# Will this change to a Trainium2 kernel pass its check?

The kernel runs 3 model parts in a row (mamba780, stable3, mt5d) on the 8 cores of one Trainium2 chip. It is written with Tile and Bass and kept as a source tree under src/, which a build step joins into one file. The check builds it, runs it in the instruction-level simulator with the race detector on, and compares the outputs with a reference. The source before the change passes.

## The change

~~~diff
--- a/src/common/clock.py
+++ b/src/common/clock.py
@@ -1,10 +1,11 @@
 from src.common.arena import BF16
 COLUMNS = 256
-def warm(g, bank, count):
+def warm(g, bank, count, behind=None):
     k, out = g.consts, g.arena.bank(bank)[:, :COLUMNS]
-    for _ in range(count):
+    if behind is not None:
+        g.nc.tensor.matmul(out, k.ident[:], behind[:, 0, :128].unsqueeze(1).to_broadcast([128, 2, 128]), start=True, stop=True)
+    for _ in range(count - 1):
         g.nc.tensor.matmul(out, k.ident[:], k.ones32[:].bitcast(BF16), start=True, stop=True)
-    if count:
-        g.pe.up(g.nc.tensor.matmul(out, k.ident[:], k.ones32[:].bitcast(BF16), start=True, stop=True))
-        g.finished(k.ident, k.ones32, g.arena.pairs[bank // 2])
+    g.pe.up(g.nc.tensor.matmul(out, k.ident[:], k.ones32[:].bitcast(BF16), start=True, stop=True))
+    g.finished(k.ident, k.ones32, g.arena.pairs[bank // 2], *(() if behind is None else (behind,)))
 
--- a/src/mamba780/norm.py
+++ b/src/mamba780/norm.py
@@ -1,5 +1,6 @@
 from concourse import mybir
 from src.common.arena import BF16
+from src.common.clock import warm
 from src.mamba780 import config as c
 Act, Alu = mybir.ActivationFunctionType, mybir.AluOpType
 def norm(g, p, at):
@@ -16,6 +17,7 @@
             nc.vector.wait_ge(*at.early)
         gain = p.g_a[:, 6 * half:6 * half + 6].unsqueeze(2).to_broadcast([128, 6, 128])
         at.xt = dve.up(nc.vector.tensor_tensor(p.xt[:, 6 * half:6 * half + 6, :], ps[:, :768].rearrange("p (k t) -> p k t", k=6), gain, Alu.mult))
+    warm(g, 5, 6)
     nc.scalar.wait_ge(*at.x)
     squares = act.up(nc.scalar.activation(p.junk[:], p.x[:], Act.Square, accum_out=p.ssq[:]))
     nc.scalar.wait_ge(pool.sem, at.ready["ident"])
--- a/src/schedule.py
+++ b/src/schedule.py
@@ -24,14 +24,14 @@
     with g.section("mamba in"):
         at.x = g.stream.vectors("m_x", nc.scalar, [(m.x, m.x[:], ins["mamba780_x"][:, :])])
         at.early = g.stream.vectors("m_early", nc.scalar, m_load.early(m, ins))
+        at.rows = g.stream.vectors("rows", nc.scalar, g.vectors.loads)
         at.pid = nc.sync.partition_id()
+        at.late = g.stream.vectors("m_late", nc.sync, m_load.late(m, ins, at.pid))
         at.w_pair = g.stream.vectors("m_pair", nc.sync, m_load.pair(m, ins))
         m_load.gate(g, m, ins, at)
-        at.late = g.stream.vectors("m_late", nc.sync, m_load.late(m, ins, at.pid))
-        at.rows = g.stream.vectors("rows", nc.sync, g.vectors.loads)
         m_load.weights(g, m, ins, at, at.pid)
         s_load.cache(g, s.k, ins["stable3_k_past"], range(1))
-        g.stream.vectors("s_vectors", nc.sync, s_load.vectors(s, ins))
+        s_vectors = g.stream.vectors("s_vectors", nc.sync, s_load.vectors(s, ins))
         s_load.cache(g, s.k, ins["stable3_k_past"], range(1, 12))
         s_load.projections(g, s, ins)
         switch(g, LOG_EXP)
@@ -39,9 +39,11 @@
         at.cleared = links.clear(g, m)
         queries.clear(g, s)
         masks.masks(g, s, at)
+        s_norm.constants(g, s, s_vectors)
         conv.diagonals(g, m, at, range(3, 5), at.early, 7)
         m_norm.norm(g, m, at)
         decay.steps(g, m, at)
+        warm(g, 5, 4)
         switch(g, EXP_TANH)
         conv.diagonals(g, m, at, range(0, 3), at.late, 6)
         at.pair = conv.conv(g, m, at, m.w_pair, at.w_pair, (3, 2), (4, 5))
@@ -51,8 +53,11 @@
         links.links(g, m, at)
         conv.skips(g, m, at)
         at.val = conv.conv(g, m, at, m.w_val, at.w_val, (0, 3), (6, 7))
+        warm(g, 5, 5)
         links.weighted(g, m, at)
+        warm(g, 5, 3)
         mix.mix(g, m, at)
+        warm(g, 5, 3)
         mix.parts(g, m, at)
         switch(g, LOG_EXP)
     x.deal(m.every[:].bitcast(INT32), m.mine[:].bitcast(INT32), "R p S c -> S p R c")
@@ -69,7 +74,9 @@
     with g.section("attention"):
         own = s_load.residual(g, s, m.y0, nc.gpsimd.partition_id())
         s_norm.stats(g, s, at, m.y0)
+        warm(g, 2, 14, m.y0)
         s_norm.norm(g, s, at, m.y0)
+        warm(g, 2, 4)
         project.project(g, s, at)
         v_loads = s_load.cache(g, s.v, ins["stable3_v_past"], range(8))
         nc.sync.wait_ge(*own)
@@ -79,12 +86,12 @@
         t_load.heads(g, ins, at.pid, ("w_q", "w_k", "w_v"), (t.wq, t.wk, t.wv))
         s_load.rest_weights(g, s, ins, at.pid)
         values.clear(g, s, at)
-        project.turn(g, s, at, 0)
+        project.turn(g, s, at)
+        project.product(g, s, at)
         queries.queries(g, s, at)
         scores.scores(g, s, at, 0)
         scored = [at.scored]
-        project.turn(g, s, at, 1)
-        project.product(g, s, at)
+        project.spread(g, s, at)
         softmax.new_scores(g, s, at)
         scores.rows(g, s, at, 0, scored[0])
         scores.scores(g, s, at, 1)
--- a/src/stable3/norm.py
+++ b/src/stable3/norm.py
@@ -2,24 +2,31 @@
 from src.common.arena import BF16
 from src.stable3 import config as c
 Act, Alu, Axis = mybir.ActivationFunctionType, mybir.AluOpType, mybir.AxisListType
+def constants(g, p, ticket):
+    nc, pool = g.nc, g.pool
+    nc.gpsimd.wait_ge(*ticket)
+    pool.up(nc.gpsimd.tensor_scalar(p.turn[:, 1, :c.ROT], p.turn[:, 1, :c.ROT], -1.0, None, Alu.mult))
+    pool.up(nc.gpsimd.tensor_copy(p.gain[:], p.gb[:]))
+    g.finished(p.turn, p.gain, p.gb)
 def stats(g, p, at, y0):
     nc, k, act, dve, pool = g.nc, g.consts, g.act, g.dve, g.pool
     x = y0[:].rearrange("p r c -> p (r c)")
-    at.sin = pool.up(nc.gpsimd.tensor_scalar(p.turn[:, 1, :c.ROT], p.turn[:, 1, :c.ROT], -1.0, None, Alu.mult))
-    at.gain = pool.up(nc.gpsimd.tensor_copy(p.gain[:], p.gb[:]))
     sums = at.arrived = dve.up(nc.vector.tensor_reduce(p.sums[:], x.rearrange("p (i c) -> p i c", i=3), Axis.X, Alu.add))
     nc.vector.wait_ge(dve.sem, sums)
     mean = dve.up(nc.vector.scalar_tensor_tensor(p.sums[:], p.sums[:], 1.0, p.weights[:], Alu.mult, Alu.mult, accum_out=p.mean[:]))
-    nc.scalar.wait_ge(dve.sem, mean)
     for i, span in enumerate((slice(0, c.REPEAT), slice(c.REPEAT, c.INNER))):
-        squares = act.up(nc.scalar.activation(p.h[:, span], x[:, span], Act.Square, bias=p.mean[:], accum_out=p.sq[:, i:i + 1]))
+        squares = act.up(nc.scalar.activation(p.h[:, span], x[:, span], Act.Square, accum_out=p.sq[:, i:i + 1]))
+    nc.vector.wait_ge(dve.sem, mean)
+    square = dve.up(nc.vector.tensor_tensor(p.mean2[:], p.mean[:], p.mean[:], Alu.mult))
     nc.vector.wait_ge(act.sem, squares)
     var = dve.up(nc.vector.scalar_tensor_tensor(p.var[:], p.sq[:, 0:1], 2.0, p.sq[:, 1:2], Alu.mult, Alu.add))
+    nc.vector.wait_ge(dve.sem, var)
+    var = dve.up(nc.vector.scalar_tensor_tensor(p.var[:], p.var[:], 1.0 / c.D, p.mean2[:], Alu.mult, Alu.subtract))
     nc.scalar.wait_ge(dve.sem, var)
-    log = act.up(nc.scalar.activation(p.log[:], p.var[:], Act.Ln, scale=1.0 / c.D, bias=k.eps6[:]))
+    log = act.up(nc.scalar.activation(p.log[:], p.var[:], Act.Ln, bias=k.eps6[:]))
     nc.scalar.wait_ge(act.sem, log)
     at.rstd = act.up(nc.scalar.activation(p.rstd[:], p.log[:], Act.Exp, scale=-0.5))
-    g.finished(y0, p.sums, p.weights, p.mean, p.h, p.sq, p.var, p.log, p.rstd, p.turn, p.gain, p.gb, k.eps6)
+    g.finished(y0, p.sums, p.weights, p.mean, p.h, p.sq, p.var, p.mean2, p.log, p.rstd, k.eps6)
 def norm(g, p, at, y0):
     nc, k, pe, act, dve, pool = g.nc, g.consts, g.pe, g.act, g.dve, g.pool
     x = y0[:].rearrange("p r c -> p (r c)")
@@ -27,8 +34,6 @@
     for out, cols in ((slice(0, c.INNER), slice(0, c.INNER)), (slice(c.INNER, c.D), slice(0, c.REPEAT))):
         at.h = dve.up(nc.vector.tensor_scalar(p.h[:, out], x[:, cols], p.mean[:], p.rstd[:], Alu.add, Alu.mult))
     nc.tensor.wait_ge(dve.sem, at.h)
-    nc.vector.wait_ge(pool.sem, at.gain)
-    nc.scalar.wait_ge(pool.sem, at.gain)
     for bank, tiles in ((0, range(0, 6)), (1, range(6, 14)), (5, range(14, c.KT))):
         ps = g.arena.bank(bank, BF16)
         for i, kt in enumerate(tiles):
--- a/src/stable3/plan.py
+++ b/src/stable3/plan.py
@@ -15,9 +15,9 @@
         take(second, "every", [c.HEAD, 32 * c.B + 32], BF16)
         for name, shape, dtype in (
             ("gb", [128, 2, c.KT], BF16), ("gain", [128, 2, c.KT], F32), ("turn", [c.B, 2, 2 * c.ROT], BF16),
-            ("sums", [128, 3], F32), ("weights", [128, 3], F32), ("mean", [128, 1], F32), ("sq", [128, 2], F32), ("var", [128, 1], F32),
+            ("sums", [128, 3], F32), ("weights", [128, 3], F32), ("mean", [128, 1], F32), ("sq", [128, 2], F32), ("var", [128, 1], F32), ("mean2", [128, 1], F32),
             ("log", [128, 1], F32), ("rstd", [128, 1], F32),
-            ("ht", [128, c.KT, c.B], BF16), ("q", [c.B, c.HEADS, 2 * c.PAD + c.HEAD], BF16), ("k_new", [c.B, c.HEADS, c.HEAD], BF16), ("straight", [c.B, 2, c.HEADS, 2 * c.ROT], F32), ("swap", [c.B, 2, c.HEADS, 2, c.ROT], F32),
+            ("ht", [128, c.KT, c.B], BF16), ("q", [c.B, c.HEADS, 2 * c.PAD + c.HEAD], BF16), ("k_new", [c.B, c.HEADS, c.HEAD], BF16), ("straight", [c.B, 2, c.HEADS, 2 * c.ROT], F32), ("swap", [c.B, 2, c.HEADS, 2, c.ROT], F32), ("k_raw", [c.B, c.HEADS, c.HEAD], F32),
             ("v_new", [c.B, c.OWN], BF16), ("s_new", [c.B, c.HEADS], F32),
             ("new", [128, c.THIRDS], F32), ("top", [128, c.THIRDS], F32), ("shift_by", [128, c.THIRDS], F32), ("total", [128, c.THIRDS], F32),
             ("p_new", [128, c.THIRDS], F32), ("inverse", [128, c.THIRDS], F32),
--- a/src/stable3/project.py
+++ b/src/stable3/project.py
@@ -12,33 +12,39 @@
                                     start=kt == 0, stop=kt == c.KT - 1)
     at.qkv = pe.up(last)
     g.finished(p.ht, *p.w, *g.arena.pairs[1:3])
-def turn(g, p, at, i):
+def turn(g, p, at):
     nc, pe, act, dve = g.nc, g.pe, g.act, g.dve
-    ps = g.arena.bank(2 + i)[:c.B, :c.OWN].rearrange("p (h e) -> p h e", h=c.HEADS)
-    out = p.k_new[:] if i else p.q[:, :, c.PAD:c.PAD + c.HEAD]
+    nc.scalar.wait_ge(pe.sem, at.qkv)
+    at.k_raw = act.up(nc.scalar.copy(p.k_raw[:].rearrange("p h e -> p (h e)"), g.arena.bank(3)[:c.B, :c.OWN]))
+    act.up(nc.scalar.copy(p.v_new[:], g.arena.bank(4)[:c.B, :c.OWN]))
     nc.vector.wait_ge(pe.sem, at.qkv)
-    nc.vector.wait_ge(g.pool.sem, at.sin)
+    at.turned = rotate(g, p, nc.vector, dve, g.arena.bank(2)[:c.B, :c.OWN].rearrange("p (h e) -> p h e", h=c.HEADS), p.q[:, :, c.PAD:c.PAD + c.HEAD], 0)
+    g.finished(p.q, p.k_raw, p.v_new, p.turn, p.straight, p.swap, *g.arena.pairs[1:3])
+def rotate(g, p, engine, count, source, out, i):
     shape = [c.B, c.HEADS, 2 * c.ROT]
-    dve.up(nc.vector.tensor_tensor(p.straight[:, i], ps[:, :, :2 * c.ROT], p.turn[:, 0, :].unsqueeze(1).to_broadcast(shape), Alu.mult))
+    count.up(engine.tensor_tensor(p.straight[:, i], source[:, :, :2 * c.ROT], p.turn[:, 0, :].unsqueeze(1).to_broadcast(shape), Alu.mult))
     for s in range(2):
         sin = p.turn[:, 1, c.ROT * s:c.ROT * (s + 1)].unsqueeze(1).to_broadcast([c.B, c.HEADS, c.ROT])
-        crossed = dve.up(nc.vector.tensor_tensor(p.swap[:, i, :, s, :], ps[:, :, c.ROT * (1 - s):c.ROT * (2 - s)], sin, Alu.mult))
-    plain = dve.up(nc.vector.tensor_copy(out[:, :, 2 * c.ROT:], ps[:, :, 2 * c.ROT:]))
-    nc.vector.wait_ge(dve.sem, crossed)
-    at.turned = dve.up(nc.vector.tensor_tensor(out[:, :, :2 * c.ROT], p.straight[:, i], p.swap[:, i].rearrange("p h s r -> p h (s r)"), Alu.add))
-    g.finished(p.k_new if i else p.q, p.turn, p.straight, p.swap, g.arena.pairs[1])
+        crossed = count.up(engine.tensor_tensor(p.swap[:, i, :, s, :], source[:, :, c.ROT * (1 - s):c.ROT * (2 - s)], sin, Alu.mult))
+    count.up(engine.tensor_copy(out[:, :, 2 * c.ROT:], source[:, :, 2 * c.ROT:]))
+    engine.wait_ge(count.sem, crossed)
+    return count.up(engine.tensor_tensor(out[:, :, :2 * c.ROT], p.straight[:, i], p.swap[:, i].rearrange("p h s r -> p h (s r)"), Alu.add))
 def product(g, p, at):
-    nc, pe, act, dve = g.nc, g.pe, g.act, g.dve
-    nc.scalar.wait_ge(pe.sem, at.qkv)
-    act.up(nc.scalar.copy(p.v_new[:], g.arena.bank(4)[:c.B, :c.OWN]))
-    nc.vector.wait_ge(dve.sem, at.turned)
-    both = dve.up(nc.vector.tensor_tensor(p.product[:], p.q[:, :, c.PAD:c.PAD + c.HEAD], p.k_new[:], Alu.mult))
-    nc.vector.wait_ge(dve.sem, both)
+    nc, act, dve, pool = g.nc, g.act, g.dve, g.pool
+    nc.gpsimd.wait_ge(act.sem, at.k_raw)
+    turned = rotate(g, p, nc.gpsimd, pool, p.k_raw[:], p.k_new[:], 1)
+    nc.gpsimd.wait_ge(pool.sem, turned)
+    nc.gpsimd.wait_ge(dve.sem, at.turned)
+    at.product = pool.up(nc.gpsimd.tensor_tensor(p.product[:], p.q[:, :, c.PAD:c.PAD + c.HEAD], p.k_new[:], Alu.mult))
+    g.finished(p.q, p.k_raw, p.k_new, p.turn, p.straight, p.swap, p.product)
+def spread(g, p, at):
+    nc, dve = g.nc, g.dve
+    nc.vector.wait_ge(g.pool.sem, at.product)
     summed = dve.up(nc.vector.tensor_reduce(p.s_new[:], p.product[:], Axis.X, Alu.add))
     nc.vector.wait_ge(dve.sem, summed)
     shape = [c.B, 2, 16, 2]
     new = p.s_new[:].rearrange("p (a l) -> p a l", a=2).unsqueeze(2).to_broadcast(shape)
     for q in range(2):
         at.s_spread = dve.up(nc.vector.tensor_tensor(p.s_spread[:, q], p.by_seq[:, q].unsqueeze(1).unsqueeze(3).to_broadcast(shape), new, Alu.mult))
-    g.finished(p.v_new, p.q, p.k_new, p.product, p.s_new, p.s_spread, p.by_seq, g.arena.pairs[2])
+    g.finished(p.product, p.s_new, p.s_spread, p.by_seq)
 
--- a/src/stable3/scores.py
+++ b/src/stable3/scores.py
@@ -5,7 +5,7 @@
     for ready in at.qb.values():
         nc.tensor.wait_ge(*ready)
     if n == 1:
-        nc.tensor.wait_ge(dve.sem, at.turned)
+        nc.tensor.wait_ge(g.act.sem, at.k_raw)
     elif n == 2:
         nc.tensor.wait_ge(dve.sem, at.st[0])
     for i in range(c.IN_THIRD):
~~~

## Review

The change moves loads between queues, adds warm calls on banks 5 and 2, splits rotate off from turn, and alters how stable3 norm computes the variance. In what order does src/schedule.py issue the sections, and where do the new warm calls fall in that order?

~~~text
$ cat -n src/schedule.py | sed -n '1,80p'
1	from types import SimpleNamespace
2	from concourse import mybir
3	import concourse.bass as bass
4	from src.common import consts
5	from src.common.clock import warm
6	from src.common.tables import EXP_TANH, LOG_EXP, switch
7	from src.mamba780 import conv, decay, finish, gate, links, mix
8	from src.mamba780 import load as m_load
9	from src.mamba780 import norm as m_norm
10	from src.mt5d import add_out, cross_attention, forward, own_attention, prepare, source
11	from src.mt5d import load as t_load
12	from src.mt5d import norm as t_norm
13	from src.stable3 import config as sc
14	from src.stable3 import keys, masks, out, project, queries, scores, softmax, values
15	from src.stable3 import load as s_load
16	from src.stable3 import norm as s_norm
17	Engine = mybir.EngineType
18	ORDERED = {Engine.PE, Engine.Activation, Engine.DVE, Engine.Pool}
19	INT32 = mybir.dt.int32
20	def by_core(columns):
21	    return columns.rearrange("t (r c) -> t r c", r=8)
22	def mamba(g, m, s, t, at, x, ins, outs, turns):
23	    nc = g.nc
24	    with g.section("mamba in"):
25	        at.x = g.stream.vectors("m_x", nc.scalar, [(m.x, m.x[:], ins["mamba780_x"][:, :])])
26	        at.early = g.stream.vectors("m_early", nc.scalar, m_load.early(m, ins))
27	        at.pid = nc.sync.partition_id()
28	        at.w_pair = g.stream.vectors("m_pair", nc.sync, m_load.pair(m, ins))
29	        m_load.gate(g, m, ins, at)
30	        at.late = g.stream.vectors("m_late", nc.sync, m_load.late(m, ins, at.pid))
31	        at.rows = g.stream.vectors("rows", nc.sync, g.vectors.loads)
32	        m_load.weights(g, m, ins, at, at.pid)
33	        s_load.cache(g, s.k, ins["stable3_k_past"], range(1))
34	        g.stream.vectors("s_vectors", nc.sync, s_load.vectors(s, ins))
35	        s_load.cache(g, s.k, ins["stable3_k_past"], range(1, 12))
36	        s_load.projections(g, s, ins)
37	        switch(g, LOG_EXP)
38	        at.ready = consts.build(g)
39	        at.cleared = links.clear(g, m)
40	        queries.clear(g, s)
41	        masks.masks(g, s, at)
42	        conv.diagonals(g, m, at, range(3, 5), at.early, 7)
43	        m_norm.norm(g, m, at)
44	        decay.steps(g, m, at)
45	        switch(g, EXP_TANH)
46	        conv.diagonals(g, m, at, range(0, 3), at.late, 6)
47	        at.pair = conv.conv(g, m, at, m.w_pair, at.w_pair, (3, 2), (4, 5))
48	        decay.fade(g, m, at)
49	        at.vectors = g.vectors.turn(g, at.rows, 7)
50	        gate.gate(g, m, at)
51	        links.links(g, m, at)
52	        conv.skips(g, m, at)
53	        at.val = conv.conv(g, m, at, m.w_val, at.w_val, (0, 3), (6, 7))
54	        links.weighted(g, m, at)
55	        mix.mix(g, m, at)
56	        mix.parts(g, m, at)
57	        switch(g, LOG_EXP)
58	    x.deal(m.every[:].bitcast(INT32), m.mine[:].bitcast(INT32), "R p S c -> S p R c")
59	    with g.section("turn a"):
60	        turns.turn("ADADADADADADADAD")
61	    with g.section("mamba out"):
62	        finish.finish(g, m, at)
63	    x.gather(m.y0[:], m.y[:], "R p c -> S p R c")
64	    nc.gpsimd.dma_start(out=by_core(outs[0][:, :]), in_=m.y0[:])
65	    with g.section("turn b"):
66	        turns.turn("ADADADADADADAD")
67	def stable(g, m, s, t, at, x, ins, outs, turns):
68	    nc = g.nc
69	    with g.section("attention"):
70	        own = s_load.residual(g, s, m.y0, nc.gpsimd.partition_id())
71	        s_norm.stats(g, s, at, m.y0)
72	        s_norm.norm(g, s, at, m.y0)
73	        project.project(g, s, at)
74	        v_loads = s_load.cache(g, s.v, ins["stable3_v_past"], range(8))
75	        nc.sync.wait_ge(*own)
76	        nc.sync.wait_ge(g.pe.sem, at.h_read)
77	        v_loads += s_load.cache(g, s.v, ins["stable3_v_past"], range(8, 12))
78	        s_load.head_weights(g, s, ins, at.pid)
79	        t_load.heads(g, ins, at.pid, ("w_q", "w_k", "w_v"), (t.wq, t.wk, t.wv))
80	        s_load.rest_weights(g, s, ins, at.pid)
~~~

The printed schedule does not show where PSUM banks live. How does arena.py allocate PSUM banks and pairs?

~~~text
$ cat -n src/common/arena.py | sed -n '1,31p'
1	from concourse import mybir
2	from src.common import memory
3	BF16, F32 = mybir.dt.bfloat16, mybir.dt.float32
4	BYTES = {BF16: 2, F32: 4}
5	class Region:
6	    def __init__(self, arena, start, end):
7	        self.arena, self.start, self.end, self.at = arena, start, end, start
8	    def again(self, skip=0):
9	        return Region(self.arena, self.start + skip, self.end)
10	    def take(self, name, shape, dtype, owner=None):
11	        count = BYTES[dtype]
12	        for n in shape[1:]:
13	            count *= n
14	        at = (self.at + 31) // 32 * 32
15	        assert at + count <= self.end, f"{name}: {at + count - self.end} bytes too many"
16	        self.at = at + count
17	        tensor = self.arena.nc.alloc_sbuf_tensor_at(name, list(shape), dtype, offset=self.arena.base + at)
18	        if owner is not None:
19	            owner.append(tensor)
20	        return tensor
21	class Arena:
22	    def __init__(self, nc, stack):
23	        self.nc = nc
24	        slab = stack.enter_context(nc.sbuf_tensor("arena", [128, memory.SIZE], mybir.dt.uint8))
25	        self.base = nc.lookup_mloc(slab).addr
26	        for name, (start, end) in memory.SPANS.items():
27	            setattr(self, name, Region(self, start, end))
28	        self.pairs = [nc.alloc_psum_tensor(f"pair{i}", [128, 1024], F32) for i in range(4)]
29	    def bank(self, i, dtype=F32):
30	        span = self.pairs[i // 2][:, 512 * (i % 2):512 * (i % 2) + 512]
31	        return span if dtype is F32 else span.bitcast(dtype)
~~~

Where in mamba780/norm.py does warm on bank 5 fall, and what had PE waited for by then?

~~~text
$ cat -n src/mamba780/norm.py | sed -n '1,34p'
1	from concourse import mybir
2	from src.common.arena import BF16
3	from src.mamba780 import config as c
4	Act, Alu = mybir.ActivationFunctionType, mybir.AluOpType
5	def norm(g, p, at):
6	    nc, k, pe, act, dve, pool = g.nc, g.consts, g.pe, g.act, g.dve, g.pool
7	    nc.tensor.wait_ge(pool.sem, at.ready["ident"])
8	    nc.tensor.wait_ge(*at.x)
9	    for half in range(2):
10	        ps = g.arena.bank(half, BF16)
11	        for i in range(6):
12	            turned = nc.tensor.transpose(ps[:, 128 * i:128 * i + 128], p.x[:, 6 * half + i::c.KT], k.ident[:])
13	        done = pe.up(turned)
14	        nc.vector.wait_ge(pe.sem, done)
15	        if half == 0:
16	            nc.vector.wait_ge(*at.early)
17	        gain = p.g_a[:, 6 * half:6 * half + 6].unsqueeze(2).to_broadcast([128, 6, 128])
18	        at.xt = dve.up(nc.vector.tensor_tensor(p.xt[:, 6 * half:6 * half + 6, :], ps[:, :768].rearrange("p (k t) -> p k t", k=6), gain, Alu.mult))
19	    nc.scalar.wait_ge(*at.x)
20	    squares = act.up(nc.scalar.activation(p.junk[:], p.x[:], Act.Square, accum_out=p.ssq[:]))
21	    nc.scalar.wait_ge(pool.sem, at.ready["ident"])
22	    nc.scalar.wait_ge(act.sem, squares)
23	    log = act.up(nc.scalar.activation(p.log[:], p.ssq[:], Act.Ln, scale=1.0 / c.D, bias=k.eps5[:]))
24	    nc.scalar.wait_ge(act.sem, log)
25	    at.rstd = act.up(nc.scalar.activation(p.rstd[:], p.log[:], Act.Exp, scale=-0.5))
26	    nc.vector.wait_ge(pool.sem, at.ready["after32"])
27	    nc.vector.wait_ge(act.sem, at.rstd)
28	    diag = dve.up(nc.vector.tensor_scalar(p.rdiag[:], k.ident32[:], p.rstd[:], None, Alu.mult))
29	    nc.tensor.wait_ge(dve.sem, diag)
30	    ps = g.arena.bank(2)[:, :128]
31	    done = pe.up(nc.tensor.matmul(ps, k.ones32[:], p.rdiag[:], start=True, stop=True))
32	    nc.vector.wait_ge(pe.sem, done)
33	    at.rb = dve.up(nc.vector.tensor_copy(p.rb[:], ps))
34	    g.finished(p.x, p.xt, p.g_a, p.junk, p.ssq, p.log, p.rstd, p.rdiag, p.rb, k.ident, k.ident32, k.ones32, k.eps5, *g.arena.pairs[:2])
~~~

Arena.bank maps bank 5 to the upper half of pairs[2] and banks 2 and 3 to pairs[1]. Which engines read banks 4 and 5 after conv.conv fills them, and with which waits do later PE writes follow?

~~~text
$ cat -n src/mamba780/conv.py | sed -n '1,58p'
1	from concourse import mybir
2	from src.common.arena import BF16
3	from src.mamba780 import config as c
4	Act, Alu = mybir.ActivationFunctionType, mybir.AluOpType
5	def diagonals(g, p, at, tiles, ticket, bank):
6	    nc, k, pe, act, dve = g.nc, g.consts, g.pe, g.act, g.dve
7	    tp = g.arena.bank(bank, BF16)
8	    nc.tensor.wait_ge(g.pool.sem, at.ready["ident"])
9	    nc.tensor.wait_ge(*ticket)
10	    for m in tiles:
11	        last = nc.tensor.transpose(tp[:, c.TAPS * m:c.TAPS * m + c.TAPS], p.taps[:, 128 * m:128 * m + 128], k.ident[:c.TAPS, :c.TAPS])
12	    done = pe.up(last)
13	    span = slice(c.TAPS * tiles.start, c.TAPS * tiles.stop)
14	    nc.vector.wait_ge(pe.sem, done)
15	    taps = dve.up(nc.vector.tensor_scalar(p.taps_t[:, span], tp[:, span], 0.5, None, Alu.mult))
16	    (nc.vector if tiles.start else nc.scalar).wait_ge(dve.sem, taps)
17	    for m in tiles:
18	        for j in range(c.TAPS):
19	            tap, out = p.taps_t[:, c.TAPS * m + j:c.TAPS * m + j + 1], p.tap_diag[:, m, j, :]
20	            if tiles.start:
21	                at.diag[m] = dve.sem, dve.up(nc.vector.tensor_scalar(out, k.ident[:], tap, None, Alu.mult))
22	            else:
23	                at.diag[m] = act.sem, act.up(nc.scalar.activation(out, k.ident[:], Act.Copy, scale=tap))
24	    g.finished(p.taps, p.taps_t, p.tap_diag, k.ident, g.arena.pairs[bank // 2])
25	def skips(g, p, at):
26	    nc, k, dve = g.nc, g.consts, g.dve
27	    nc.vector.wait_ge(*at.late)
28	    for h in range(c.HEADS):
29	        half = slice(64 * (h % 2), 64 * (h % 2) + 64)
30	        at.skip = dve.up(nc.vector.tensor_scalar(p.skip_diag[half, h // 2, :], k.ident[half, :], p.skip[half, h:h + 1], None, Alu.mult))
31	    g.finished(p.skip, p.skip_diag, k.ident)
32	def conv(g, p, at, weights, ready, tiles, banks):
33	    nc, pe, act, dve = g.nc, g.pe, g.act, g.dve
34	    first, n = tiles
35	    span = slice(first, first + n)
36	    ps = g.arena.bank(banks[0])[:, :128 * n].rearrange("p (m t) -> p m t", m=n)
37	    nc.tensor.wait_ge(*ready)
38	    for m in range(n):
39	        for kt in range(c.KT):
40	            last = nc.tensor.matmul(ps[:, m, :], weights[:, kt, 128 * m:128 * m + 128], p.xt[:, kt, :], start=kt == 0, stop=kt == c.KT - 1)
41	    done = pe.up(last)
42	    nc.vector.wait_ge(pe.sem, done)
43	    nc.vector.wait_ge(dve.sem, at.rb)
44	    wide = dve.up(nc.vector.tensor_tensor(p.wide[:, span, 3:], ps, p.rb[:].unsqueeze(1).to_broadcast([128, n, 128]), Alu.mult))
45	    nc.tensor.wait_ge(dve.sem, wide)
46	    nc.tensor.wait_ge(*at.diag[first + n - 1])
47	    nc.tensor.wait_ge(g.pool.sem, at.cleared)
48	    ps = g.arena.bank(banks[1])[:, :128 * n].rearrange("p (m t) -> p m t", m=n)
49	    for m in range(first, first + n):
50	        for j in range(c.TAPS):
51	            last = nc.tensor.matmul(ps[:, m - first, :], p.tap_diag[:, m, j, :], p.wide[:, m, j:j + 128], start=j == 0, stop=j == c.TAPS - 1)
52	    done = pe.up(last)
53	    nc.scalar.wait_ge(pe.sem, done)
54	    tanh = act.up(nc.scalar.activation(p.tanh[:, span, :], ps, Act.Tanh))
55	    nc.vector.wait_ge(act.sem, tanh)
56	    ready = dve.up(nc.vector.scalar_tensor_tensor(p.ut[:, span, :], p.tanh[:, span, :], 1.0, ps, Alu.add, Alu.mult))
57	    g.finished(p.ut, p.tanh, p.wide, p.tap_diag, p.rb, p.xt, weights, g.arena.pairs[banks[0] // 2], g.arena.pairs[banks[1] // 2])
58	    return ready
~~~

Schedule lines 54 to 56 place weighted, mix and parts next to the added warm(g, 5, ...) calls. Does links.py write or read bank 5, and which waits does PE hold there?

~~~text
$ cat -n src/mamba780/links.py | sed -n '1,35p'
1	from concourse import mybir
2	from src.common.arena import BF16
3	from src.mamba780 import config as c
4	Alu = mybir.AluOpType
5	def clear(g, p):
6	    nc, pool = g.nc, g.pool
7	    pool.up(nc.gpsimd.memset(p.wide[:, :, 0:3], 0.0))
8	    cleared = pool.up(nc.gpsimd.memset(p.vd[:], 0.0))
9	    g.finished(p.wide, p.vd)
10	    return cleared
11	def links(g, p, at):
12	    nc, k, pe, act, dve = g.nc, g.consts, g.pe, g.act, g.dve
13	    ps = g.arena.bank(2)[:, :128]
14	    nc.tensor.wait_ge(dve.sem, at.pair)
15	    done = pe.up(nc.tensor.matmul(ps, p.ut[:, 3, :], p.ut[:, 4, :], start=True, stop=True))
16	    nc.vector.wait_ge(pe.sem, done)
17	    gm = dve.up(nc.vector.tensor_tensor(p.gm[:], ps, k.upto32[:], Alu.mult))
18	    nc.vector.wait_ge(dve.sem, gm)
19	    nc.vector.wait_ge(act.sem, at.fade)
20	    at.link = dve.up(nc.vector.tensor_tensor(p.link[:], p.fade[:], p.gm[:].unsqueeze(1).to_broadcast([128, c.HEADS, 128]), Alu.mult))
21	    g.finished(p.ut, p.gm, p.fade, p.link, k.upto32, g.arena.pairs[1])
22	def weighted(g, p, at):
23	    nc, k, pe, dve, pool = g.nc, g.consts, g.pe, g.dve, g.pool
24	    ps = g.arena.bank(3, BF16)[:, :c.OWN]
25	    nc.tensor.wait_ge(dve.sem, at.val)
26	    for m in range(c.TILES):
27	        last = nc.tensor.transpose(ps[:, 128 * m:128 * m + 128], p.ut[:, m, :], k.ident[:])
28	    done = pe.up(last)
29	    nc.vector.wait_ge(pe.sem, done)
30	    nc.vector.wait_ge(pool.sem, at.cleared)
31	    for e in range(2):
32	        at.vd = dve.up(nc.vector.tensor_tensor(
33	            p.vd[:, e::2, 64 * e:64 * e + 64], ps.rearrange("p (j e c) -> p j e c", e=2, c=64)[:, :, e, :],
34	            p.dt[:, e::2].unsqueeze(2).to_broadcast([128, c.TILES, 64]), Alu.mult))
35	    g.finished(p.ut, p.vd, p.dt, k.ident, g.arena.pairs[1])
~~~

The change adds warm(g, 5, 3) before and after mix.mix. Which PSUM banks does mix.py use, and could a live result lie in bank 5 when warm overwrites it?

~~~text
$ cat -n src/mamba780/mix.py | sed -n '1,41p'
1	from concourse import mybir
2	from src.common.arena import F32
3	from src.mamba780 import config as c
4	Act, Alu = mybir.ActivationFunctionType, mybir.AluOpType
5	def mix(g, p, at):
6	    nc, pe, act, dve = g.nc, g.pe, g.act, g.dve
7	    ps = g.arena.bank(4)[:, :c.OWN].rearrange("p (m t) -> p m t", m=c.TILES)
8	    nc.tensor.wait_ge(dve.sem, at.skip)
9	    nc.tensor.wait_ge(dve.sem, at.vd)
10	    for m in range(c.TILES):
11	        nc.tensor.matmul(ps[:, m, :], p.skip_diag[:, m, :], p.ut[:, m, :], start=True, stop=False)
12	        for e in range(2):
13	            last = nc.tensor.matmul(ps[:, m, :], p.vd[:, 2 * m + e, :], p.link[:, 2 * m + e, :], start=False, stop=e == 1)
14	    done = pe.up(last)
15	    nc.vector.wait_ge(pe.sem, done)
16	    nc.vector.wait_ge(dve.sem, at.sg)
17	    at.mg = dve.up(nc.vector.tensor_tensor(p.mg[:], ps, p.sgo[:], Alu.mult))
18	    m = dve.up(nc.vector.tensor_tensor(p.m[:], ps, p.sg[:], Alu.mult))
19	    nc.scalar.wait_ge(dve.sem, m)
20	    at.m2 = act.up(nc.scalar.activation(p.m2[:], p.m[:], Act.Square))
21	    g.finished(p.skip_diag, p.ut, p.vd, p.link, p.mg, p.m, p.m2, p.sg, p.sgo, g.arena.pairs[2])
22	def parts(g, p, at):
23	    nc, k, pe, act, dve = g.nc, g.consts, g.pe, g.act, g.dve
24	    nc.tensor.wait_ge(*at.w_o)
25	    nc.tensor.wait_ge(dve.sem, at.mg)
26	    for i, bank in enumerate((0, 1, 2, 3)):
27	        ps = g.arena.bank(bank)[:, :2 * c.OUT]
28	        for m in range(c.TILES):
29	            last = nc.tensor.matmul(ps, p.mg[:, m, :], p.w_o[:, m, 2 * c.OUT * i:2 * c.OUT * (i + 1)], start=m == 0, stop=m == c.TILES - 1)
30	        done = pe.up(last)
31	        out, count, copy = p.mine[:, 2 * i:2 * i + 2, :c.OUT], *((act, nc.scalar.copy) if i % 2 else (dve, nc.vector.tensor_copy))
32	        (nc.scalar if i % 2 else nc.vector).wait_ge(pe.sem, done)
33	        count.up(copy(out, ps.rearrange("p (s c) -> p s c", s=2)))
34	    ps = g.arena.bank(5)[:, :1]
35	    nc.tensor.wait_ge(act.sem, at.m2)
36	    for m in range(c.TILES):
37	        last = nc.tensor.matmul(ps, p.m2[:, m, :], k.ones[:], start=m == 0, stop=m == c.TILES - 1)
38	    done = pe.up(last)
39	    nc.vector.wait_ge(pe.sem, done)
40	    dve.up(nc.vector.tensor_copy(p.mine[:, :, c.OUT:].bitcast(F32), ps.unsqueeze(1).to_broadcast([128, 8, 1])))
41	    g.finished(p.w_o, p.mg, p.m2, p.mine, k.ones, *g.arena.pairs[:3])
~~~

Ahead of the early warm, mamba780/norm.py has PE wait for ready["ident"] (line 7) and at.x (line 8). Does consts.build write ones32 before that count?

~~~text
$ cat -n src/common/consts.py | sed -n '1,29p'
1	from concourse import mybir
2	from src.common.arena import BF16, F32
3	Alu = mybir.AluOpType
4	class Consts:
5	    def __init__(self, region):
6	        self.tensors = []
7	        def take(name, shape, dtype):
8	            return region.take(name, shape, dtype, self.tensors)
9	        self.ident = take("ident", [128, 128], BF16)
10	        self.ident32 = take("ident32", [128, 128], F32)
11	        self.ones32 = take("ones32", [128, 128], F32)
12	        self.upto32 = take("upto32", [128, 128], F32)
13	        self.after32 = take("after32", [128, 128], F32)
14	        self.eps5 = take("eps5", [128, 1], F32)
15	        self.eps6 = take("eps6", [128, 1], F32)
16	        self.ones = take("ones", [128, 1], BF16)
17	def build(program):
18	    nc, k, pool, ready = program.nc, program.consts, program.pool, {}
19	    for tensor, value in ((k.eps5, 1e-5), (k.eps6, 1e-6), (k.ones, 1.0)):
20	        pool.up(nc.gpsimd.memset(tensor[:], value))
21	    for name, sign, compare in (("ident", 1, Alu.is_equal), ("ident32", 1, Alu.is_equal), ("ones32", 0, None),
22	                                ("upto32", 1, Alu.is_ge), ("after32", -1, Alu.is_gt)):
23	        out = getattr(k, name)[:]
24	        filled = ready[name] = pool.up(nc.gpsimd.memset(out, 1.0))
25	        if compare:
26	            nc.gpsimd.wait_ge(pool.sem, filled)
27	            ready[name] = pool.up(nc.gpsimd.affine_select(out, out, [[sign, 128]], compare, 0.0, base=0, channel_multiplier=-sign))
28	    program.finished(*k.tensors)
29	    return ready
~~~

scores.py line 8 waited on dve for n == 1 and now waits on act for k_raw, while v_new is copied from bank 4 afterwards. Which banks do scores(0), scores(1) and scores(2) overwrite?

~~~text
$ cat -n src/stable3/scores.py | sed -n '1,29p'
1	from src.stable3 import config as c
2	def scores(g, p, at, n):
3	    nc, pe, dve = g.nc, g.pe, g.dve
4	    banks = g.arena.pairs[n % 2]
5	    for ready in at.qb.values():
6	        nc.tensor.wait_ge(*ready)
7	    if n == 1:
8	        nc.tensor.wait_ge(dve.sem, at.turned)
9	    elif n == 2:
10	        nc.tensor.wait_ge(dve.sem, at.st[0])
11	    for i in range(c.IN_THIRD):
12	        pair = c.IN_THIRD * n + i
13	        tile, done = p.k[pair // c.IN_TILE], 0
14	        for j, (first, shifts) in enumerate(c.CUTS):
15	            count, chunk, col = len(shifts), 128 * (5 * (pair % c.IN_TILE) + j), 64 * i + 8 * first
16	            last = nc.tensor.matmul(banks[:, col:col + 8 * count], tile[:, chunk:chunk + 128], p.qb[:, done:done + count, :, 2 * pair:2 * pair + 2],
17	                                    start=(i % 8, j) == (0, 0), stop=(i % 8, j) == (7, 4), skip_group_check=True)
18	            done += count
19	    at.scored = pe.up(last)
20	    g.finished(p.qb, *p.k[2 * n:2 * n + 2], banks)
21	def rows(g, p, at, n, scored):
22	    nc, pe, dve = g.nc, g.pe, g.dve
23	    banks = g.arena.pairs[n % 2]
24	    nc.vector.wait_ge(pe.sem, scored)
25	    for quarter in range(4):
26	        quad = slice(32 * quarter, 32 * quarter + 32)
27	        src = banks[quad, :].rearrange("p (i s a l q) -> p q a s i l", s=c.LOW, a=2, l=2, q=2)[:, quarter // 2, quarter % 2]
28	        at.st[n] = dve.up(nc.vector.transpose(p.st[quad, n, :], src))
29	    g.finished(p.st, banks)
~~~

The scores wait for n == 1 must release the bank that holds k; at.turned is now the q count. How does queries.py consume p.q, which engines write its qb tiles, and which banks does it take in between?

~~~text
$ cat -n src/stable3/queries.py | sed -n '1,25p'
1	from src.common.arena import BF16
2	from src.stable3 import config as c
3	ENGINES = "DADDAD"
4	def clear(g, p):
5	    g.pool.up(g.nc.gpsimd.memset(p.q[:], 0.0))
6	    g.finished(p.q)
7	def queries(g, p, at):
8	    nc, k, pe, act, dve = g.nc, g.consts, g.pe, g.act, g.dve
9	    shifts = [d for _, cut in c.CUTS for d in cut]
10	    free = {}
11	    nc.tensor.wait_ge(dve.sem, at.turned)
12	    for i, letter in enumerate(ENGINES):
13	        bank = (0, 1, 5)[i % 3]
14	        ps = g.arena.bank(bank, BF16)[:, :2 * c.HEADS * c.B]
15	        if bank in free:
16	            nc.tensor.wait_ge(*free[bank])
17	        for j, d in enumerate(shifts[2 * i:2 * i + 2]):
18	            for h in range(c.HEADS):
19	                first = c.B * (c.HEADS * j + h)
20	                last = nc.tensor.transpose(ps[:, first:first + c.B], p.q[:, h, c.PAD + d:c.PAD + d + 128], k.ident[:c.B, :c.B])
21	        done = pe.up(last)
22	        count, engine, copy = (act, nc.scalar, nc.scalar.copy) if letter == "A" else (dve, nc.vector, nc.vector.tensor_copy)
23	        engine.wait_ge(pe.sem, done)
24	        free[bank] = at.qb[letter] = count.sem, count.up(copy(p.qb[:, 2 * i:2 * i + 2].rearrange("p i h b -> p (i h b)"), ps))
25	    g.finished(p.q, p.qb, k.ident, g.arena.pairs[0], g.arena.pairs[2])
~~~

consts.py lines 21 to 27 fill ident first and ones32 third, so ready["ident"] does not cover ones32. Which lines make PE wait, and does any before line 19 of mamba780/norm.py reach ones32?

~~~text
$ grep -rnE 'nc\.tensor\.wait_ge|ready\[|tensor_engine|engine_barrier|ones32' src
src/stable3/norm.py:29:    nc.tensor.wait_ge(dve.sem, at.h)
src/stable3/queries.py:11:    nc.tensor.wait_ge(dve.sem, at.turned)
src/stable3/queries.py:16:            nc.tensor.wait_ge(*free[bank])
src/stable3/masks.py:7:    nc.vector.wait_ge(pool.sem, at.ready["ident32"])
src/stable3/values.py:16:    nc.tensor.wait_ge(dve.sem, spread)
src/stable3/values.py:26:    nc.tensor.wait_ge(dve.sem, at.pb[n])
src/stable3/values.py:30:            nc.tensor.wait_ge(*tickets[pair // c.IN_LOAD])
src/stable3/values.py:42:    nc.tensor.wait_ge(dve.sem, at.new_diag)
src/stable3/project.py:6:    nc.tensor.wait_ge(dve.sem, at.ht_dve)
src/stable3/project.py:7:    nc.tensor.wait_ge(act.sem, at.ht_act)
src/stable3/scores.py:6:        nc.tensor.wait_ge(*ready)
src/stable3/scores.py:8:        nc.tensor.wait_ge(dve.sem, at.turned)
src/stable3/scores.py:10:        nc.tensor.wait_ge(dve.sem, at.st[0])
src/stable3/softmax.py:8:    nc.tensor.wait_ge(dve.sem, at.s_spread)
src/stable3/keys.py:19:                nc.tensor.wait_ge(*self.free[side])
src/mamba780/mix.py:8:    nc.tensor.wait_ge(dve.sem, at.skip)
src/mamba780/mix.py:9:    nc.tensor.wait_ge(dve.sem, at.vd)
src/mamba780/mix.py:24:    nc.tensor.wait_ge(*at.w_o)
src/mamba780/mix.py:25:    nc.tensor.wait_ge(dve.sem, at.mg)
src/mamba780/mix.py:35:    nc.tensor.wait_ge(act.sem, at.m2)
src/mamba780/norm.py:7:    nc.tensor.wait_ge(pool.sem, at.ready["ident"])
src/mamba780/norm.py:8:    nc.tensor.wait_ge(*at.x)
src/mamba780/norm.py:21:    nc.scalar.wait_ge(pool.sem, at.ready["ident"])
src/mamba780/norm.py:26:    nc.vector.wait_ge(pool.sem, at.ready["after32"])
src/mamba780/norm.py:29:    nc.tensor.wait_ge(dve.sem, diag)
src/mamba780/norm.py:31:    done = pe.up(nc.tensor.matmul(ps, k.ones32[:], p.rdiag[:], start=True, stop=True))
src/mamba780/norm.py:34:    g.finished(p.x, p.xt, p.g_a, p.junk, p.ssq, p.log, p.rstd, p.rdiag, p.rb, k.ident, k.ident32, k.ones32, k.eps5, *g.arena.pairs[:2])
src/mamba780/decay.py:7:    nc.tensor.wait_ge(dve.sem, at.xt)
src/mamba780/decay.py:30:    nc.tensor.wait_ge(dve.sem, at.adt_up)
src/mamba780/links.py:14:    nc.tensor.wait_ge(dve.sem, at.pair)
src/mamba780/links.py:25:    nc.tensor.wait_ge(dve.sem, at.val)
src/mamba780/gate.py:8:    nc.tensor.wait_ge(*at.w_z)
src/mamba780/conv.py:8:    nc.tensor.wait_ge(g.pool.sem, at.ready["ident"])
src/mamba780/conv.py:9:    nc.tensor.wait_ge(*ticket)
src/mamba780/conv.py:37:    nc.tensor.wait_ge(*ready)
src/mamba780/conv.py:45:    nc.tensor.wait_ge(dve.sem, wide)
src/mamba780/conv.py:46:    nc.tensor.wait_ge(*at.diag[first + n - 1])
src/mamba780/conv.py:47:    nc.tensor.wait_ge(g.pool.sem, at.cleared)
src/common/clock.py:6:        g.nc.tensor.matmul(out, k.ident[:], k.ones32[:].bitcast(BF16), start=True, stop=True)
src/common/clock.py:8:        g.pe.up(g.nc.tensor.matmul(out, k.ident[:], k.ones32[:].bitcast(BF16), start=True, stop=True))
(63 lines in all)
~~~

Between schedule line 38 and the norm stands masks.masks besides the clears and conv.diagonals, which were read. Does masks.py hold any PE instruction or wait that would place PE behind the pool fill of ones32?

~~~text
$ cat -n src/stable3/masks.py | sed -n '1,18p'
1	from concourse import mybir
2	from src.stable3 import config as c
3	Alu, Axis = mybir.AluOpType, mybir.AxisListType
4	def masks(g, p, at):
5	    nc, k, dve, pool = g.nc, g.consts, g.dve, g.pool
6	    ident = k.ident32[:]
7	    nc.vector.wait_ge(pool.sem, at.ready["ident32"])
8	    for out, pattern, axis in ((p.by_seq[:], "p (n i q) -> p q i n", Axis.X), (p.third[:], "p (n i q) -> p n (i q)", Axis.X)):
9	        dve.up(nc.vector.tensor_reduce(out, ident[:c.B, :c.B].rearrange(pattern, n=c.THIRDS, q=2), axis, Alu.add))
10	    for a in range(2):
11	        one = p.by_pair[:, :, a]
12	        dve.up(nc.vector.tensor_reduce(one, ident.rearrange("p (q a i l) -> p q i a l", q=2, a=2, l=2)[:, a], Axis.XY, Alu.add))
13	        one = p.by_head[:, a, :]
14	        dve.up(nc.vector.tensor_reduce(one, ident.rearrange("p (q a i l) -> p a l q i", q=2, a=2, l=2)[:, a], Axis.XY, Alu.add))
15	    side = dve.up(nc.vector.tensor_reduce(p.by_side[:], ident.rearrange("p (x l) -> p l x", l=2), Axis.X, Alu.add))
16	    pool.up(nc.gpsimd.memset(p.weights[:, :2], -2.0 / c.D))
17	    pool.up(nc.gpsimd.memset(p.weights[:, 2:], -1.0 / c.D))
18	    g.finished(p.by_seq, p.third, p.by_pair, p.by_head, p.by_side, p.weights, k.ident32)
~~~

masks.py holds no PE line, and ready["ident"] says nothing of ones32. The operand view and entry waits stay unproved. Does the run report a data race on ones32 at the early warm?

## Verdict

1. The change adds warm(g, 5, 6) in mamba780/norm.py, after the transposes and before line 19; warm reads k.ident and k.ones32 on PE.
2. consts.py lines 21-27: Pool fills ident, ident32, then ones32. ready["ident"] is the ident count, below that of ones32.
3. Before warm, PE waits for ready["ident"] (conv.py line 8, norm.py line 7) and for DMA tickets (conv.py line 9, norm.py line 8). masks.py holds no PE line. Previously ones32 was first read at norm.py line 31, behind diag (line 29), which DVE issues after ready["after32"] (line 26). Warm stands ahead of that, so Pool's write and PE's read of ones32 have no order: the risk that weighs most, and it likely fires.
4. Bank 5: conv's readers precede at.pair, which PE awaits in links.py line 14; mix uses bank 4, parts writes bank 5 later on PE. Closed.
5. scores(1) takes pairs[1]: queries.py line 11 awaits bank 2's reader, k_raw bank 3's. Closed.
6. Open, weighed low: the broadcast operand of warm, section entry for p.gain, p.turn and y0, and which waits cover s_vectors.

Forecast: data race.

## The check

~~~text
tile_stack_mamba780_stable3_mt5d.py: 43 modules, 1541 lines
E   concourse.bass_interp.WorkerRaceCondition: Worker process crashed during simulation: 1 (exit code 1), 2 (exit code 1), 3 (exit code 1), 4 (exit code 1), 5 (exit code 1), 6 (exit code 1), 7 (exit code 1), 8 (exit code 1)
E   Worker 1 raised bass_rust.RaceCondition: Single-core race (core 0)
E   READ(timed_kernel/ones32_96) without proper synchronization with prior op WRITE(timed_kernel/ones32_96) which is Pool instruction #13, but this READ is only synchronized with Pool instructions through #10.
E   Prior Instruction I-367 :  PL Memset out=[dt.float32@timed_kernel/ones32_96_set:[[128, 128], [1, 128]]] mode=Const constant=1065353216  update:S[pool]++1 layer=timed_kernel
E   Current Instruction I-424 :  PE Matmult out=[dt.float32@pair2_set+512:[[1024, 128], [1, 256]]] in=[dt.bfloat16@timed_kernel/ones32_96_set:[[256, 128], [1, 256]], dt.bfloat16@timed_kernel/ident_94_set:[[128, 128], [1, 128]]] start_tensor_calc=True stop_tensor_calc=True tile_size=(128, 128) tile_position=(0, 0)  layer=timed_kernel
E   Prior WRITE AP: PhysicalAccessPattern(ap=[[128, 128], [1, 128]], offset=0, dtype=dt.float32, dynamic_ap_info=None, memref='timed_kernel/ones32_96', memsetref='timed_kernel/ones32_96_set', shape_register=None, bass_ap=None)
E   Current READ AP: PhysicalAccessPattern(ap=[[256, 128], [1, 256]], offset=0, dtype=dt.bfloat16, dynamic_ap_info=None, memref='timed_kernel/ones32_96', memsetref='timed_kernel/ones32_96_set', shape_register=None, bass_ap=None)
E   Shadow view of prior WRITE:31
E   Shadow view of current READ:81
E   Prior Instruction Traceback:
E     File "test_sim_stack_mamba780_stable3_mt5d.py", line 1161, in test_tile_stack_mamba780_stable3_mt5d
E       _rtest()
E     File "test_sim_stack_mamba780_stable3_mt5d.py", line 867, in test_tile_stack_mamba780_stable3_mt5d
E       _ret = tile_stack_mamba780_stable3_mt5d_kernel(tc, ins, outs)
E     File "src/main.py:33, in tile_stack_mamba780_stable3_mt5d_kernel
E       schedule__run(g, m, s, t, common_exchange__Exchange(cc), ins, outs)
E     File "src/schedule.py:185, in schedule__run
E       schedule__mamba(g, m, s, t, at, x, ins, outs, turns)
E     File "src/schedule.py:38, in schedule__mamba
E       at.ready = common_consts__build(g)
E     File "src/common/consts.py:24, in common_consts__build
E       filled = ready[name] = pool.up(nc.gpsimd.memset(out, 1.0))
E   Current Instruction Traceback:
E     File "test_sim_stack_mamba780_stable3_mt5d.py", line 1161, in test_tile_stack_mamba780_stable3_mt5d
E       _rtest()
E     File "test_sim_stack_mamba780_stable3_mt5d.py", line 867, in test_tile_stack_mamba780_stable3_mt5d
E       _ret = tile_stack_mamba780_stable3_mt5d_kernel(tc, ins, outs)
E     File "src/main.py:33, in tile_stack_mamba780_stable3_mt5d_kernel
E       schedule__run(g, m, s, t, common_exchange__Exchange(cc), ins, outs)
E     File "src/schedule.py:185, in schedule__run
E       schedule__mamba(g, m, s, t, at, x, ins, outs, turns)
E     File "src/schedule.py:44, in schedule__mamba
E       mamba780_norm__norm(g, m, at)
E     File "src/mamba780/norm.py:20, in mamba780_norm__norm
E       common_clock__warm(g, 5, 6)
E     File "src/common/clock.py:8, in common_clock__warm
E       g.nc.tensor.matmul(out, k.ident[:], k.ones32[:].bitcast(common_arena__BF16), start=True, stop=True)
E   caused by RuntimeError: in instruction I-424: OpDebugInfo(OpDebugInfoData { op_name: None, tensorizer_id: None, filename: Some("tile_stack_mamba780_stable3_mt5d.py"), lineno: Some(280), bass_funcname: Some("common_clock__warm"), kernel_name: Some("test_tile_stack_mamba780_stable3_mt5d:timed_kernel"), 
E   (The other workers' errors are in this exception's `raised`, and on stderr.)
1 failed
~~~

## Finding the cause

The run answered yes: worker 1 reports a RaceCondition on ones32, Pool memset I-367 against PE matmul I-424 from norm.py line 20. The waits that PE held there are known. Does a wait on ready["ones32"] ahead of the early warm clear this, and does another fault stand behind it?

The message names a PE matmul (I-424, clock.py line 8, called at mamba780/norm.py line 20) that reads ones32 while it is synchronised with Pool only through instruction 10; the memset of ones32 (I-367, consts.py line 24) is Pool instruction 13. consts.py lines 21 to 27 fill ident, then ident32, then ones32, and PE waited for ready["ident"] (norm.py line 7 before the change, conv.py line 8) and for DMA tickets. Before the change the first PE read of ones32 was the matmul behind the DVE count diag, which follows ready["after32"]. The added line warm(g, 5, 6) put a read of ones32 ahead of that wait, with no other wait for its memset.

~~~diff
--- a/src/mamba780/norm.py
+++ b/src/mamba780/norm.py
@@ -17,6 +17,7 @@
             nc.vector.wait_ge(*at.early)
         gain = p.g_a[:, 6 * half:6 * half + 6].unsqueeze(2).to_broadcast([128, 6, 128])
         at.xt = dve.up(nc.vector.tensor_tensor(p.xt[:, 6 * half:6 * half + 6, :], ps[:, :768].rearrange("p (k t) -> p k t", k=6), gain, Alu.mult))
+    nc.tensor.wait_ge(pool.sem, at.ready["ones32"])
     warm(g, 5, 6)
     nc.scalar.wait_ge(*at.x)
     squares = act.up(nc.scalar.activation(p.junk[:], p.x[:], Act.Square, accum_out=p.ssq[:]))
~~~

The race on ones32 should go away, since PE then holds a Pool count that includes its memset; later warm calls follow on the same engine. The check likely passes. What remains unproved is the broadcast operand of warm in the attention section and the entry waits for p.gain, p.turn and y0.

~~~text
tile_stack_mamba780_stable3_mt5d.py: 43 modules, 1542 lines
Relative error of output 0 in the simulator: 3.768e-03
Relative error of output 1 in the simulator: 4.823e-03
Relative error of output 2 in the simulator: 7.775e-03
1 passed
~~~

## Why

The change put warm(g, 5, 6) into src/mamba780/norm.py ahead of PE's wait on diag. Its matmuls on PE read ones32, which Pool fills in src/common/consts.py after ident and ident32. PE had waited on the pool semaphore for ready["ident"], a lower count than that of the ones32 memset. The first run raised RaceCondition: the memset was Pool instruction 13, the read was synchronised through 10 only. With one added line, a PE wait for ready["ones32"] before that warm call, and the rest of the change kept, the check passed, which isolates the missing wait.

In these runs, the read of ones32 failed behind the count of an earlier Pool fill, and held where PE's wait reached the ones32 count or, before the change, a DVE result issued after ready["after32"].

Read before the verdict: src/schedule.py:1-80, src/common/arena.py:1-31, src/mamba780/norm.py:1-34, src/mamba780/conv.py:1-58, src/mamba780/links.py:1-35, src/mamba780/mix.py:1-41, src/common/consts.py:1-29, src/stable3/scores.py:1-29, src/stable3/queries.py:1-25, src/stable3/masks.py:1-18.
